# Will this change to a Trainium2 kernel pass its check?

The kernel runs 3 model parts in a row (w2v, aftf, olmo1) on the 8 cores of one Trainium2 chip. It is written with Tile and Bass and kept as a source tree under src/, which a build step joins into one file. The check builds it, runs it in the instruction-level simulator with the race detector on, and compares the outputs with a reference. The source before the change passes.

## The change

~~~diff
--- a/src/aftf/mix.py
+++ b/src/aftf/mix.py
@@ -10,13 +10,13 @@
     for k in range(8):
         step = nc.tensor.matmul(ps, lhsT=a[w][:, k, :], rhs=x[:, k], start=k == 0 and bias_row is None, stop=k == 7)
     return ps, s.pe.tick(step)
-def flip(K, s, bank, src, dst, ready):
-    nc, ps = K.nc, K.A.half(bank)
+def flip(K, s, ps, src, dst, ready):
+    nc = K.nc
     s.pe.wait(ready)
     for r in range(4):
         step = nc.tensor.transpose(ps[:, 128 * r : 128 * r + 128], src[:, 128 * r : 128 * r + 128], K.A["ident"][:, :])
     s.dve.wait(s.pe.tick(step))
-    return s.dve.tick(nc.vector.tensor_copy(dst[:, :, :], ps[:, 0:512].rearrange("p (r f) -> p r f", r=4)))
+    return s.dve.tick(nc.vector.tensor_copy(dst[:, :, :], ps.rearrange("p (r f) -> p r f", r=4)))
 def weigh(K, s, bank, src, ready):
     nc = K.nc
     s.pe.wait(ready)
@@ -37,15 +37,15 @@
         v, full = project(K, s, 1, "wv2")
         s.dve.wait(full, heavy)
         both = s.dve.tick(nc.vector.scalar_tensor_tensor(out=hvT[:, :], in0=v, scalar=vec[:, BV : BV + 1], in1=heT[:, :], op0=ALU.add, op1=ALU.mult))
-        he = flip(K, s, 4, heT, heN, heavy)
+        he = flip(K, s, a.half(3)[:, 0:512], heT, heN, heavy)
         q, full = project(K, s, 2, "wq2")
         s.act.wait(full)
         gate = s.act.tick(nc.scalar.activation(out=sig[:, :], in_=q, func=ACTF.Sigmoid, bias=vec[:, BQ : BQ + 1], scale=1.0))
-        hv = flip(K, s, 5, hvT, hvN, both)
-        s.dve.wait(weigh(K, s, 6, heN, he))
-        part = s.dve.tick(nc.vector.reciprocal(rden[:, :], a.bank(6)))
-        s.dve.wait(weigh(K, s, 7, hvN, hv), part)
-        part = s.dve.tick(nc.vector.tensor_tensor(out=rden[:, :], in0=rden[:, :], in1=a.bank(7), op=ALU.mult))
+        hv = flip(K, s, a.half(3)[:, 512:1024], hvT, hvN, both)
+        s.dve.wait(weigh(K, s, 4, heN, he))
+        part = s.dve.tick(nc.vector.reciprocal(rden[:, :], a.bank(4)))
+        s.dve.wait(weigh(K, s, 5, hvN, hv), part)
+        part = s.dve.tick(nc.vector.tensor_tensor(out=rden[:, :], in0=rden[:, :], in1=a.bank(5), op=ALU.mult))
         s.dve.wait(part, gate)
         dst = a["mix2_s"][:, :, :].rearrange("p s (h i) -> p h s i", h=2)
         for h in range(2):
@@ -53,6 +53,6 @@
             step = nc.vector.tensor_tensor(out=dst[:, h], in0=two(rden), in1=two(sig), op=ALU.mult)
         s.dve.tick(step)
         s.last(s.pe, a["x1_d"], a["wk2"], a["wv2"], a["wq2"], a["bkrow"], a["ones"], a["ident"], a["nearT"])
-        s.last(s.dve, heT, hvT, sig, heN, hvN, rden, a["mix2_s"], vec, m, *a.pair)
+        s.last(s.dve, heT, hvT, sig, heN, hvN, rden, a["mix2_s"], vec, m, *a.pair[0:3])
         s.last(s.act, heT, sig, vec, m, a.pair[1])
 
--- a/src/aftf/near.py
+++ b/src/aftf/near.py
@@ -13,7 +13,7 @@
             s.pool.wait(ready)
             masked.append(s.pool.tick(nc.gpsimd.affine_select(out=diag, in_=diag, pattern=[[-1, 128]], compare_op=ALU.is_ge, fill=0.0, base=0, channel_multiplier=1)))
         for r in range(4):
-            ps = a.half(6 + r % 2)
+            ps = a.half(4 + r % 2)
             s.pe.wait(*masked, *emptied[r - 2 : r - 1])
             for t in range(r, 4):
                 step = nc.tensor.transpose(ps[:, 128 * t : 128 * t + 128], pos[:, t, 128 * r : 128 * r + 128], a["ident"][:, :])
@@ -21,5 +21,5 @@
             emptied.append(s.dve.tick(nc.vector.tensor_copy(nearT[:, r, 128 * r : 512], ps[:, 128 * r : 512])))
         s.last(s.pe, pos, a["ident"])
         s.last(s.act, m)
-        s.last(s.dve, nearT, a.pair[3])
+        s.last(s.dve, nearT, a.pair[2])
 
--- a/src/common/mlp.py
+++ b/src/common/mlp.py
@@ -3,41 +3,56 @@
 def chunks(T):
     n = 8 if 8 * T <= 512 else 4
     return [(r, n) for r in range(0, 8, n)]
-def up(K, p, tiles=range(4)):
-    nc, a = K.nc, K.A
-    h, w, hid, T = a[p.hd], a[p.wup], a[p.hid], p.T
-    steps = [(j, r0, nr) for j in tiles for r0, nr in chunks(T)]
-    used = a.pair[0 : (min(len(steps), 4) + 1) // 2]
-    with section(K, "up_" + p.hid) as s:
-        gelus = []
-        for i, (j, r0, nr) in enumerate(steps):
-            ps = a.bank(i % 4)[:, 0 : nr * T]
-            s.pe.wait(*gelus[i - 4 : i - 3])
+class Banks:
+    def __init__(self, K, s):
+        self.K, self.s, self.i, self.emptied = K, s, 0, []
+    def take(self, n):
+        self.s.pe.wait(*self.emptied[-2:-1] if self.i > 1 else ())
+        self.i += 1
+        return self.K.A.bank(6 + (self.i - 1) % 2)[:, 0:n]
+    def give(self, mark):
+        self.emptied.append(mark)
+        return mark
+def up(K, s, p, banks, tiles):
+    nc, a, T = K.nc, K.A, p.T
+    h, w, hid = a[p.hd], a[p.wup], a[p.hid]
+    for j in tiles:
+        for r0, nr in chunks(T):
+            ps = banks.take(nr * T)
             for k in range(8):
                 cols = h[:, r0 : r0 + nr, T * k : T * k + T]
                 mm = nc.tensor.matmul(ps, lhsT=w[:, k, 128 * j : 128 * j + 128], rhs=cols, start=k == 0, stop=k == 7)
             s.act.wait(s.pe.tick(mm))
-            b = a[p.vec][:, p.bup + j : p.bup + j + 1]
-            gelus.append(s.act.tick(nc.scalar.activation(out=hid[:, j, r0 * T : r0 * T + nr * T], in_=ps, func=ACTF.Gelu_apprx_tanh, bias=b)))
-        s.last(s.pe, h, w)
-        s.last(s.act, hid, a[p.vec], *used)
-def down(K, p, tiles=range(8)):
-    nc, a = K.nc, K.A
-    w, hid, out, T = a[p.wdn], a[p.hid], a[p.ps], p.T
-    steps = [(j, r0, nr) for j in tiles for r0, nr in chunks(T)]
-    used = a.pair[2 : 2 + (min(len(steps), 4) + 1) // 2]
-    with section(K, "down_" + p.hid) as s:
-        emptied = []
-        for i, (j, r0, nr) in enumerate(steps):
-            ps = a.bank(4 + i % 4)[:, 0 : nr * T]
-            s.pe.wait(*emptied[i - 4 : i - 3])
+            b, out = a[p.vec][:, p.bup + j : p.bup + j + 1], hid[:, j, r0 * T : r0 * T + nr * T]
+            banks.give(s.act.tick(nc.scalar.activation(out=out, in_=ps, func=ACTF.Gelu_apprx_tanh, bias=b)))
+            yield
+def down(K, s, p, banks, tiles):
+    nc, a, T = K.nc, K.A, p.T
+    w, hid, out = a[p.wdn], a[p.hid], a[p.ps]
+    s.pe.wait(*banks.emptied[-1:])
+    for j in tiles:
+        for r0, nr in chunks(T):
+            ps = banks.take(nr * T)
             for k in range(4):
                 mm = nc.tensor.matmul(ps, lhsT=w[:, k, 128 * j : 128 * j + 128], rhs=hid[:, k, r0 * T : r0 * T + nr * T], start=k == 0, stop=k == 3)
-            e, copy = ((s.dve, nc.vector.tensor_copy), (s.act, nc.scalar.copy))[i % 2]
+            e, copy = ((s.dve, nc.vector.tensor_copy), (s.act, nc.scalar.copy))[banks.i % 2]
             e.wait(s.pe.tick(mm))
-            dst, src = out[:, r0 : r0 + nr, T * j : T * j + T], ps.rearrange("p (s t) -> p s t", t=T)
-            emptied.append(e.tick(copy(dst, src)))
-        s.last(s.pe, w, hid)
-        for e in (s.dve, s.act):
-            s.last(e, out, *used)
+            banks.give(e.tick(copy(out[:, r0 : r0 + nr, T * j : T * j + T], ps.rearrange("p (s t) -> p s t", t=T))))
+            yield
+def run(K, p, ups=(), downs=(), beside=None, loads=()):
+    a = K.A
+    with section(K, f"mlp_{p.hid}_{len(ups)}{len(downs)}") as s:
+        banks, other = Banks(K, s), beside and beside(K, s)
+        for n, steps in ((2, up(K, s, p, banks, ups)), (1, down(K, s, p, banks, downs))):
+            for i, _ in enumerate(steps):
+                if banks.i == 1:
+                    K.stream.put(K, s, loads, (s.pe, 1))
+                for _ in range(n if other else 0):
+                    other.step()
+        if other:
+            other.close()
+        s.last(s.pe, *([a[p.hd], a[p.wup]] if ups else []), *([a[p.wdn]] if downs else []), a[p.hid])
+        s.last(s.act, a[p.hid], *([a[p.vec]] if ups else []), a.pair[3], *([a[p.ps]] if downs else []))
+        if downs:
+            s.last(s.dve, a[p.ps], a.pair[3])
 
--- a/src/common/section.py
+++ b/src/common/section.py
@@ -16,7 +16,8 @@
                 self.engine.wait_ge(clock.sem, n)
 class Section:
     def __init__(self, nc, sems, done):
-        self.done, self.at_end = done, []
+        self.done, self.at_end, self.loads = done, [], {}
+        self.sp = Clock(nc.sync, None)
         self.clocks = [Clock(getattr(nc, e), s) for e, s in zip(ENGINES, sems)]
         self.pe, self.act, self.dve, self.pool = self.clocks
     def free(self, mark, *tensors):
--- a/src/common/stream.py
+++ b/src/common/stream.py
@@ -1,20 +1,23 @@
-from src.common.section import whole
+from src.common.section import section, whole
 RING = 4
 class Stream:
     def __init__(self, tc):
         self.ring = [tc.alloc_semaphore(f"load{i}") for i in range(RING)]
         self.turn = 0
+    def put(self, K, s, loads, *marks):
+        s.sp.wait(*marks)
+        for tensor, dst, src in loads:
+            sem = self.ring[self.turn % RING]
+            n = s.loads.get(sem.num, 0)
+            if self.turn >= RING:
+                K.nc.sync.wait_ge(sem, n)
+            s.loads[sem.num] = n + 16
+            K.nc.sync.dma_start(out=dst, in_=src).then_inc(sem, 16)
+            s.done.setdefault((sem, n + 16), []).append(whole(tensor))
+            self.turn += 1
     def issue(self, K, name, loads):
-        done, count = {}, [0] * RING
-        with K.tc.tile_critical(name="load_" + name, done=done):
-            for tensor, dst, src in loads:
-                i = self.turn % RING
-                if self.turn >= RING:
-                    K.nc.sync.wait_ge(self.ring[i], count[i])
-                count[i] += 16
-                K.nc.sync.dma_start(out=dst, in_=src).then_inc(self.ring[i], 16)
-                done.setdefault((self.ring[i], count[i]), []).append(whole(tensor))
-                self.turn += 1
+        with section(K, "load_" + name) as s:
+            self.put(K, s, loads)
 def folded(K, name, src, k=8):
     t = K.A[name]
     return t, whole(t), K.ins[src][:, :].rearrange("(p k) n -> p k n", k=k)
--- a/src/olmo1/plan.py
+++ b/src/olmo1/plan.py
@@ -3,8 +3,8 @@
 GATE_AT = (0, 46, 86, 70)
 DOWN_AT = (26, 34, 181, 143)
 PLAN = {
-    **{f"gate{i}": (GATE_AT[i] * KB, (128, 2, 8, 256), BF16, (6, 6, 12, 13)[i], 16) for i in range(4)},
-    **{f"upw{i}": (GATE_AT[i] * KB + 8 * KB, (128, 2, 8, 256), BF16, (6, 6, 12, 13)[i], 16) for i in range(4)},
+    **{f"gate{i}": (GATE_AT[i] * KB, (128, 2, 8, 256), BF16, (8, 9, 12, 13)[i], 16) for i in range(4)},
+    **{f"upw{i}": (GATE_AT[i] * KB + 8 * KB, (128, 2, 8, 256), BF16, (8, 9, 12, 13)[i], 16) for i in range(4)},
     **{f"dn{i}": (DOWN_AT[i] * KB, (128, 8, 2, 256), BF16, (15, 15, 14, 14)[i], 17) for i in range(4)},
     "z3_s": (67 * KB, (128, 16, 32), BF16, 15, 16),
     "z3_d": (135 * KB, (128, 8, 512), BF16, 15, 16),
--- a/src/schedule.py
+++ b/src/schedule.py
@@ -26,58 +26,52 @@
     load_(K, "first", load.first(K))
     load.vectors(K)
     consts.make(K)
-    load_(K, "second", load.second(K) + aftf_load.early(K))
-    load.biases(K)
-    aftf_load.vectors(K)
-    olmo1_load.vectors(K)
     with exchange.round_of(K, 8, "h0_d0", "h0_d1", "mixA_d", "mixB_d", "hA_d", "hB_d", "pA_d", "x1_d"):
+        w2v_enter.run(K, 0)
+        load.cast(K)
         for b in range(2):
-            w2v_enter.run(K, b)
             project.columns(K, w2v_enter.COLUMNS[b])
-            exchange.gather(K, a[f"h0_d{b}"][:, :, :], a[f"h0_s{b}"][:, :, :].rearrange("p k t -> p (k t)"))
+            gather_rows(K, f"h0_d{b}", f"h0_s{b}")
+            if b == 0:
+                w2v_enter.run(K, 1)
+        qkv.run(K, 0)
+        qkv.run(K, 1, load.second(K) + aftf_load.early(K))
+        load.biases(K)
         load.residual(K)
-        qkv.run(K, 0)
-        qkv.run(K, 1)
         attend.run(K, w2v.A, (0, 1))
-        exchange.scatter(K, a["mixA_d"][:, :, :], a["mixA_s"][:, :, :])
-        attend.run(K, w2v.B, (0,))
+        scatter(K, "mixA_d", "mixA_s")
+        aftf_load.vectors(K)
+        olmo1_load.vectors(K)
         aftf_load.biases(K)
         project.run(K, A)
         project.columns(K, A)
-        exchange.gather(K, a["hA_d"][:, :, :], a["hA_s"][:, :, :].rearrange("p k t -> p (k t)"))
-        attend.run(K, w2v.B, (1,))
-        exchange.scatter(K, a["mixB_d"][:, :, :], a["mixB_s"][:, :, :])
-        mlp.up(K, A)
-        load_(K, "olmo1_0", olmo1_load.gate_up(K, 0) + olmo1_load.gate_up(K, 1))
-        mlp.down(K, A)
-        exchange.scatter(K, a["pA_d"][:, :, :], a["pA_s"][:, :, :])
+        gather_rows(K, "hA_d", "hA_s")
+        mlp.run(K, A, range(4), range(8), beside=lambda K, s: attend.Attend(K, s, w2v.B, (0, 1)))
+        scatter(K, "pA_d", "pA_s")
+        scatter(K, "mixB_d", "mixB_s")
+        near.run(K)
         project.run(K, B)
+        finish.run(K, A)
+        load_(K, "aftf_late", aftf_load.late(K) + olmo1_load.gate_up(K, 0))
+        enter.run(K, a["yA"])
         project.columns(K, B)
-        exchange.gather(K, a["hB_d"][:, :, :], a["hB_s"][:, :, :].rearrange("p k t -> p (k t)"))
-        near.run(K)
-        load_(K, "aftf_late", aftf_load.late(K))
-        finish.run(K, A)
-        enter.run(K, a["yA"])
-        mlp.up(K, B, (0, 1))
+        gather_rows(K, "hB_d", "hB_s")
         project.columns(K, aftf_groups.ENTER)
-        exchange.gather(K, a["x1_d"][:, :, :], a["x1_s"][:, :, :].rearrange("p k t -> p (k t)"))
-    mlp.up(K, B, (2, 3))
+        gather_rows(K, "x1_d", "x1_s")
+    mlp.run(K, B, range(4), loads=olmo1_load.gate_up(K, 1))
     with exchange.round_of(K, 5, "y0_root", "mix2_d", "h2_d", "p2_d", "pB_d"):
+        mix.run(K)
+        scatter(K, "mix2_d", "mix2_s")
         stores.send_stripes(K, a["y0_root"], w2v.A.stripes, a["yA"])
-        mlp.down(K, B, (0, 1))
-        mix.run(K)
-        exchange.scatter(K, a["mix2_d"][:, :, :], a["mix2_s"][:, :, :])
-        mlp.down(K, B, (2, 3, 4))
+        mlp.run(K, B, downs=(0, 1, 2, 3, 4))
         project.run(K, C)
-        mlp.down(K, B, (5, 6))
+        mlp.run(K, B, downs=(5, 6))
         project.columns(K, C)
-        exchange.gather(K, a["h2_d"][:, :, :], a["h2_s"][:, :, :].rearrange("p k t -> p (k t)"))
-        mlp.down(K, B, (7,))
-        exchange.scatter(K, a["pB_d"][:, :, :], a["pB_s"][:, :, :])
-        load_(K, "olmo1_2", olmo1_load.gate_up(K, 2) + olmo1_load.gate_up(K, 3))
-        mlp.up(K, C)
-        mlp.down(K, C)
-        exchange.scatter(K, a["p2_d"][:, :, :], a["p2_s"][:, :, :])
+        gather_rows(K, "h2_d", "h2_s")
+        mlp.run(K, B, downs=(7,))
+        scatter(K, "pB_d", "pB_s")
+        mlp.run(K, C, range(4), range(8), loads=olmo1_load.gate_up(K, 2) + olmo1_load.gate_up(K, 3))
+        scatter(K, "p2_d", "p2_s")
     with exchange.round_of(K, 3, "y0_root", "y1_root", "z3_d"):
         finish.run(K, B)
         load_(K, "olmo1_4", olmo1_load.down(K, 0) + olmo1_load.down(K, 1) + olmo1_load.down(K, 2) + olmo1_load.down(K, 3))
@@ -89,7 +83,7 @@
         stores.send_stripes(K, a["y1_root"], ((0, 1), (256, 1)), a["y2"])
     down.selector(K)
     with exchange.round_of(K, 6, "res3", "hid3_d0", "hid3_d1", "hid3_d2", "hid3_d3", "y2_root"):
-        exchange.scatter(K, a["res3"][:, :, :], a["y2c"][:, :, :])
+        scatter(K, "res3", "y2c")
         for q in range(4):
             gateup.quarter(K, q)
             exchange.gather(K, a[f"hid3_d{q}"][:, :, :], a[f"hid3_s{q}"][:, :, :].rearrange("p j t -> p (j t)"))
@@ -98,4 +92,8 @@
         down.run(K)
         stores.send_columns(K, a["y2_root"], a["y3"])
     stores.store(K, 2, a["y2_root"])
+def gather_rows(K, dst, src):
+    exchange.gather(K, K.A[dst][:, :, :], K.A[src][:, :, :].rearrange("p k t -> p (k t)"))
+def scatter(K, dst, src):
+    exchange.scatter(K, K.A[dst][:, :, :], K.A[src][:, :, :])
 
--- a/src/w2v/attend.py
+++ b/src/w2v/attend.py
@@ -10,25 +10,32 @@
         stop = min(end, (q // 256 + 1) * 256)
         yield q - g.spans[b][0], q // 256, q % 256 // 32, (stop - q) // 32
         q = stop
-def run(K, g, blocks):
-    a, todo = K.A, [u for b in blocks for u in units(g, b)]
-    n = len(todo)
-    ends = {sum(u[0] <= b for u in todo): b for b in blocks}
-    with section(K, f"attend{g.name}{blocks[0]}") as s:
-        exps, scaled, flipped, copied = [], [], [], []
-        for i in range(n + 5):
-            if i < n:
-                exps.append(weigh(K, s, g, todo[i], i, exps[i - 2 : i - 1], flipped[i - 4 : i - 3]))
-            if 0 <= i - 1 < n:
-                scaled.append(scale(K, s, i - 1, exps[i - 1]))
-            if 0 <= i - 3 < n:
-                flipped.append(flip(K, s, i - 3, scaled[i - 3], copied[i - 5 : i - 4]))
-            if 0 <= i - 4 < n:
-                copied.append(copy(K, s, todo[i - 4], i - 4, flipped[i - 4]))
-            if i - 4 in ends:
-                mix(K, s, g, ends[i - 4], copied[i - 6 : i - 4])
+class Attend:
+    def __init__(self, K, s, g, blocks):
+        self.K, self.s, self.g, self.blocks, self.i = K, s, g, blocks, 0
+        self.todo = [u for b in blocks for u in units(g, b)]
+        self.ends = {sum(u[0] <= b for u in self.todo): b for b in blocks}
+        self.exps, self.scaled, self.flipped, self.copied, self.mixed = [], [], [], [], []
+    def step(self):
+        K, s, g, i, n, copied = self.K, self.s, self.g, self.i, len(self.todo), self.copied
+        if i < n:
+            self.exps.append(weigh(K, s, g, self.todo[i], i, self.exps[i - 2 : i - 1], self.flipped[i - 4 : i - 3]))
+        if 0 <= i - 1 < n:
+            self.scaled.append(scale(K, s, i - 1, self.exps[i - 1]))
+        if 0 <= i - 4 < n:
+            copied.append(copy(K, s, self.todo[i - 4], i - 4, self.flipped[i - 4]))
+        if 0 <= i - 3 < n:
+            self.flipped.append(flip(K, s, i - 3, self.scaled[i - 3], copied[-1:]))
+        if i - 4 in self.ends:
+            self.mixed.append(mix(K, s, g, self.ends[i - 4], copied[i - 6 : i - 4], self.mixed[-1:]))
+        self.i += 1
+        return self.i < n + 5
+    def close(self):
+        while self.step():
+            pass
+        s, g, a, blocks = self.s, self.g, self.K.A, self.blocks
         s.last(s.pe, a["q" + g.name], a["kT"], a["v"], a["ident"], *(a[f"p{i}"] for i in range(4)), *(a[f"pT{2 * b + e}"] for b in blocks for e in range(2)))
-        s.last(s.dve, a[f"mix{g.name}_s"], a["att1"], a.pair[2], a.pair[3])
+        s.last(s.dve, a[f"mix{g.name}_s"], a["att1"], a.pair[2])
         s.last(s.act, a.pair[0], a.pair[1], a.pair[2])
 def weigh(K, s, g, unit, i, pair_free, p_free):
     nc, a = K.nc, K.A
@@ -52,7 +59,7 @@
     s.dve.wait(s.dve.tick(nc.vector.reciprocal(st[:, 2:3], st[:, 1:2])))
     return s.dve.tick(nc.vector.tensor_scalar(out=p[:, :], in0=p[:, :], scalar1=st[:, 2:3], scalar2=None, op0=ALU.mult))
 def flip(K, s, i, ready, bank_free):
-    nc, p, ps = K.nc, K.A[f"p{i % 4}"], K.A.half(4 + i % 2)
+    nc, p, ps = K.nc, K.A[f"p{i % 4}"], K.A.half(4)
     s.pe.wait(ready, *bank_free)
     for r in range(5):
         step = nc.tensor.transpose(ps[:, 128 * r : 128 * r + 128], p[:, 128 * r : 128 * r + 128], K.A["ident"][:, :])
@@ -60,17 +67,17 @@
 def copy(K, s, unit, i, ready):
     nc, a = K.nc, K.A
     b, e, _, c = unit
-    cols = a.half(4 + i % 2)[:, 0:640].rearrange("p (r t) -> p r t", r=5)
+    cols = a.half(4)[:, 0:640].rearrange("p (r t) -> p r t", r=5)
     clock, put = (s.dve, nc.vector.tensor_copy) if i % 4 == 3 else (s.act, nc.scalar.copy)
     clock.wait(ready)
     if e is None:
         put(a[f"pT{2 * b}"][:, :, c : c + 64], cols[:, :, 0:64])
         return clock.tick(put(a[f"pT{2 * b + 1}"][:, :, c : c + 64], cols[:, :, 64:128]))
     return clock.tick(put(a[f"pT{2 * b + e}"][:, :, c : c + 128], cols))
-def mix(K, s, g, b, ready):
+def mix(K, s, g, b, ready, bank_free):
     nc, a, n = K.nc, K.A, g.spans[b][1]
-    out = a.pair[3][:, b, 0:n]
-    s.pe.wait(*ready)
+    out = a.bank(5)[:, 0:n]
+    s.pe.wait(*ready, *bank_free)
     for r in range(5):
         for e in range(2):
             rows = slice(64 * e, 64 * e + 64)
@@ -80,5 +87,8 @@
         dst = a[f"mix{g.name}_s"][:, s0 : s0 + ns, 32 * h : 32 * h + 32]
         src = out[:, c : c + 32 * ns].rearrange("p (s i) -> p s i", i=32)
         step = nc.vector.tensor_copy(dst, src)
-    s.dve.tick(step)
+    return s.dve.tick(step)
+def run(K, g, blocks):
+    with section(K, f"attend{g.name}{blocks[0]}") as s:
+        Attend(K, s, g, blocks).close()
 
--- a/src/w2v/groups.py
+++ b/src/w2v/groups.py
@@ -7,5 +7,5 @@
         T=g.mine, mix=f"mix{n}_d", w="wo1", x="x" + n, z="zg", h=f"h{n}_s", scratch="stg1", row="AB".index(n), vec="vec1", gain=GM, bias=BM, eps=EPS,
         after="bd1", bank=bank, hd=f"h{n}_d", wup="wup1", hid="hid" + n, bup=BUP, wdn="wdn1", ps=f"p{n}_s", pd=f"p{n}_d", y="y" + n, all=f"y{n}_all",
     )
-GROUP = {"A": names(A, 0), "B": names(B, 4)}
+GROUP = {"A": names(A, 0), "B": names(B, 0)}
 
--- a/src/w2v/load.py
+++ b/src/w2v/load.py
@@ -22,7 +22,8 @@
     for name, c, n in (("g_a", GA, 8), ("b_a", BA, 8), ("b_q", BQ, 1), ("b_k", BK, 1), ("b_v", BV, 1), ("g_m", GM, 8), ("b_m", BM, 8)):
         nc.scalar.dma_start(out=s[:, c : c + n], in_=i["w2v_" + name][:].rearrange("(p k) -> p k", k=n))
     nc.scalar.dma_start(out=s[:, BUP : BUP + 4], in_=i["w2v_b_up"][:].rearrange("(j p) -> p j", p=128), allow_slow_non_contiguous=True)
-    nc.gpsimd.tensor_copy(K.A["vec1"][:, 0:39], s[:, 0:39])
+def cast(K):
+    K.nc.gpsimd.tensor_copy(K.A["vec1"][:, 0:39], K.A["vec1_b"][:, 0:39])
 def biases(K):
     nc, i, a = K.nc, K.ins, K.A
     nc.scalar.dma_start(out=a["bo1"][:, :], in_=i["w2v_b_o"][:].unsqueeze(0).broadcast_to([96, 1024]))
--- a/src/w2v/plan.py
+++ b/src/w2v/plan.py
@@ -8,15 +8,15 @@
     "wk1": (123 * KB, (128, 8, 128), BF16, 0, 1),
     "wv1": (125 * KB, (128, 8, 128), BF16, 0, 1),
     "vT": (190 * KB, (128, 640), BF16, 1, 1),
-    "qA": (46 * KB, (128, 512), BF16, 1, 5),
-    "qB": (47 * KB, (128, 768), BF16, 1, 5),
-    "kT": (48 * KB + 512, (128, 1280), BF16, 1, 5),
-    "v": (51 * KB, (128, 10, 128), BF16, 1, 5),
-    "p0": (54 * KB, (128, 640), BF16, 2, 5),
-    "p1": (54 * KB + 1280, (128, 640), BF16, 2, 5),
-    "p2": (54 * KB + 2560, (128, 640), BF16, 2, 5),
-    "p3": (54 * KB + 3840, (128, 640), BF16, 2, 5),
-    **{f"pT{i}": ((164, 181)[i // 2] * KB + 4480 * (i % 2), (128, 5, 448), BF16, 2, 5) for i in range(4)},
+    "qA": (46 * KB, (128, 512), BF16, 1, 6),
+    "qB": (47 * KB, (128, 768), BF16, 1, 6),
+    "kT": (48 * KB + 512, (128, 1280), BF16, 1, 6),
+    "v": (51 * KB, (128, 10, 128), BF16, 1, 6),
+    "p0": (54 * KB, (128, 640), BF16, 2, 6),
+    "p1": (54 * KB + 1280, (128, 640), BF16, 2, 6),
+    "p2": (54 * KB + 2560, (128, 640), BF16, 2, 6),
+    "p3": (54 * KB + 3840, (128, 640), BF16, 2, 6),
+    **{f"pT{i}": ((0, 181)[i // 2] * KB + 4480 * (i % 2), (128, 5, 448), BF16, 2, 6) for i in range(4)},
     "wo1": (70 * KB, (128, 8, 1024), BF16, 0, 7),
     "wup1": (86 * KB, (128, 8, 512), BF16, 0, 9),
     "wdn1": (94 * KB, (128, 4, 1024), BF16, 0, 11),
@@ -46,7 +46,7 @@
     "bd1": (68 * KB, (96, 1024), BF16, 0, 13),
     "st1": (62 * KB + 512, (128, 2, 16), F32, 0, 1),
     "stg1": (197 * KB + 768, (128, 2, 16), F32, 4, 13),
-    "att1": (63 * KB, (128, 20, 4), F32, 2, 5),
+    "att1": (63 * KB, (128, 20, 4), F32, 2, 6),
     "zg": (64 * KB, (96, 1024), BF16, 4, 7),
 }
 
--- a/src/w2v/qkv.py
+++ b/src/w2v/qkv.py
@@ -4,11 +4,12 @@
 from src.w2v.load import BK, BQ, BV
 def parts(h, k):
     return h[:, :, 80 * k : 80 * k + 64], h[:, :, 80 * k + 64 : 80 * k + 80]
-def run(K, b):
+def run(K, b, loads=()):
     nc, a = K.nc, K.A
     h, vec, kT, v = a[f"h0_d{b}"], a["vec1"], a["kT"], a["v"]
     with section(K, f"qkv{b}") as s:
         vT = biased(K, s, a["vT"], 0, a.pair[0], BV, s.pe.tick(columns(K, a.pair[0], "wv1", h)))
+        K.stream.put(K, s, loads, vT)
         biased(K, s, kT, BLOCK * b, a.pair[1], BK, s.pe.tick(columns(K, a.pair[1], "wk1", h)))
         queries(K, s, b, s.pe.tick(columns(K, a.pair[2], "wq1", h)))
         s.pe.wait(vT)
~~~

## Review

The change moves PSUM banks, SBUF placements, loads and the order of src/schedule.py. Which files lie under src/, so that the placement, section and stream code can be opened?

~~~text
$ wc -l src/*
    1 src/NAME
    3 src/aftf/config.py
   14 src/aftf/enter.py
    7 src/aftf/groups.py
   22 src/aftf/load.py
   57 src/aftf/mix.py
   24 src/aftf/near.py
   37 src/aftf/plan.py
  206 src/build.py
   28 src/common/arena.py
   15 src/common/consts.py
   21 src/common/context.py
   37 src/common/exchange.py
   16 src/common/finish.py
   42 src/common/mlp.py
   16 src/common/norms.py
   37 src/common/project.py
   38 src/common/section.py
   11 src/common/stores.py
   23 src/common/stream.py
    5 src/common/types.py
    6 src/main.py
    2 src/olmo1/config.py
   26 src/olmo1/down.py
   31 src/olmo1/enter.py
   22 src/olmo1/gateup.py
   15 src/olmo1/load.py
   22 src/olmo1/plan.py
  100 src/schedule.py
    8 src/shards.py
   83 src/w2v/attend.py
   22 src/w2v/config.py
   15 src/w2v/enter.py
   10 src/w2v/groups.py
   33 src/w2v/load.py
   51 src/w2v/plan.py
   44 src/w2v/qkv.py
 1150 total
~~~

The listing gave every file of src/, with src/common/section.py at 38 lines. How does a section order its clocks, wait on semaphores, and release tensors to Tile?

~~~text
$ cat -n src/common/section.py | sed -n '1,38p'
1	from contextlib import contextmanager
2	ENGINES = ("tensor", "scalar", "vector", "gpsimd")
3	def whole(t):
4	    return t[tuple(slice(None) for _ in t.shape)]
5	class Clock:
6	    def __init__(self, engine, sem):
7	        self.engine, self.sem, self.n, self.seen = engine, sem, 0, {}
8	    def tick(self, step):
9	        step.then_inc(self.sem, 1)
10	        self.n += 1
11	        return self, self.n
12	    def wait(self, *marks):
13	        for clock, n in marks:
14	            if self.seen.get(clock, 0) < n:
15	                self.seen[clock] = n
16	                self.engine.wait_ge(clock.sem, n)
17	class Section:
18	    def __init__(self, nc, sems, done):
19	        self.done, self.at_end = done, []
20	        self.clocks = [Clock(getattr(nc, e), s) for e, s in zip(ENGINES, sems)]
21	        self.pe, self.act, self.dve, self.pool = self.clocks
22	    def free(self, mark, *tensors):
23	        self.done.setdefault((mark[0].sem, mark[1]), []).extend(map(whole, tensors))
24	    def last(self, clock, *tensors):
25	        self.at_end.append((clock, tensors))
26	    def close(self):
27	        for clock, tensors in self.at_end:
28	            self.free((clock, clock.n), *tensors)
29	        for c in self.clocks:
30	            if c.n:
31	                self.done.setdefault((c.sem, c.n), [])
32	@contextmanager
33	def section(K, name):
34	    done = {}
35	    with K.nc.named_scope(name), K.tc.tile_critical(name=name, done=done):
36	        s = Section(K.nc, K.sems, done)
37	        yield s
38	        s.close()
~~~

Section.close files in done the last tick of each engine that ticked, and Clock.n starts at 0 in each section. Which lines of src/common give the arena that the sections use?

~~~text
$ grep -rnE . src/common/arena.py
1:from src.common.types import BF16, F32
2:SIZE = 205 * 1024
3:PAIRS = 4
4:def width(shape, dtype):
5:    n = 4 if dtype == F32 else 2
6:    for d in shape[1:]:
7:        n *= d
8:    return n
9:def check(plan):
10:    rows = [(o, o + width(s, t), a, b, n) for n, (o, s, t, a, b) in plan.items()]
11:    for i, (lo, hi, a, b, n) in enumerate(rows):
12:        assert hi <= SIZE and lo % 32 == 0, f"{n} ends at {hi}"
13:        for lo2, hi2, a2, b2, n2 in rows[:i]:
14:            assert hi <= lo2 or hi2 <= lo or b < a2 or b2 < a, f"{n} and {n2} share bytes in stages {max(a, a2)}..{min(b, b2)}"
15:class Arena:
16:    def __init__(self, nc, slab, plan):
17:        check(plan)
18:        base = nc.lookup_mloc(slab).addr
19:        self.t = {n: nc.alloc_sbuf_tensor_at(n, list(s), t, offset=base + o) for n, (o, s, t, _, _) in plan.items()}
20:        for name, shape in (("y0_root", [1280, 1024]), ("y1_root", [512, 1024]), ("y2_root", [256, 2048])):
21:            self.t[name] = nc.dram_tensor(name, shape, BF16)
22:        self.pair = [nc.alloc_psum_tensor(f"pair{i}", [128, 2, 512], F32) for i in range(PAIRS)]
23:    def __getitem__(self, name):
24:        return self.t[name]
25:    def bank(self, i):
26:        return self.pair[i // 2][:, i % 2, :]
27:    def half(self, i):
28:        return self.pair[i // 2][:, i % 2, :].bitcast(BF16)
~~~

arena.py lines 9 to 14 compare bytes only between plan entries whose stage ranges meet; half(3) is bank 3, in pair[1]. What does src/w2v/plan.py place, where and for which stages?

~~~text
$ cat -n src/w2v/plan.py | sed -n '1,51p'
1	from src.common.types import BF16, F32
2	KB = 1024
3	PLAN = {
4	    **{f"xe{b}": ((155 + 2 * b) * KB, (80, 1024), BF16, 0, 0) for b in range(2)},
5	    **{f"h0_s{b}": (159 * KB + 1280 * b, (128, 8, 80), BF16, 0, 1) for b in range(2)},
6	    **{f"h0_d{b}": (10 * KB * b, (128, 8, 640), BF16, 0, 1) for b in range(2)},
7	    "wq1": (121 * KB, (128, 8, 128), BF16, 0, 1),
8	    "wk1": (123 * KB, (128, 8, 128), BF16, 0, 1),
9	    "wv1": (125 * KB, (128, 8, 128), BF16, 0, 1),
10	    "vT": (190 * KB, (128, 640), BF16, 1, 1),
11	    "qA": (46 * KB, (128, 512), BF16, 1, 5),
12	    "qB": (47 * KB, (128, 768), BF16, 1, 5),
13	    "kT": (48 * KB + 512, (128, 1280), BF16, 1, 5),
14	    "v": (51 * KB, (128, 10, 128), BF16, 1, 5),
15	    "p0": (54 * KB, (128, 640), BF16, 2, 5),
16	    "p1": (54 * KB + 1280, (128, 640), BF16, 2, 5),
17	    "p2": (54 * KB + 2560, (128, 640), BF16, 2, 5),
18	    "p3": (54 * KB + 3840, (128, 640), BF16, 2, 5),
19	    **{f"pT{i}": ((164, 181)[i // 2] * KB + 4480 * (i % 2), (128, 5, 448), BF16, 2, 5) for i in range(4)},
20	    "wo1": (70 * KB, (128, 8, 1024), BF16, 0, 7),
21	    "wup1": (86 * KB, (128, 8, 512), BF16, 0, 9),
22	    "wdn1": (94 * KB, (128, 4, 1024), BF16, 0, 11),
23	    "xA": (102 * KB, (64, 1024), F32, 0, 8),
24	    "xB": (106 * KB, (96, 1024), F32, 0, 13),
25	    "xAb": (110 * KB, (64, 1024), BF16, 0, 1),
26	    "xBb": (112 * KB, (96, 1024), BF16, 0, 1),
27	    "mixA_s": (114 * KB, (128, 8, 64), BF16, 2, 4),
28	    "mixA_d": (115 * KB, (128, 8, 64), BF16, 0, 4),
29	    "mixB_s": (116 * KB, (128, 8, 96), BF16, 3, 7),
30	    "mixB_d": (117 * KB + 512, (128, 8, 96), BF16, 0, 7),
31	    "hA_s": (121 * KB, (128, 8, 64), BF16, 4, 6),
32	    "hB_s": (122 * KB, (128, 8, 96), BF16, 7, 9),
33	    "hA_d": (127 * KB, (128, 8, 512), BF16, 0, 6),
34	    "hB_d": (143 * KB, (128, 8, 768), BF16, 0, 9),
35	    "hidA": (155 * KB, (128, 4, 512), BF16, 6, 6),
36	    "hidB": (159 * KB, (128, 4, 768), BF16, 9, 11),
37	    "pA_s": (165 * KB, (128, 8, 512), BF16, 6, 8),
38	    "pA_d": (173 * KB, (128, 8, 512), BF16, 0, 8),
39	    "pB_s": (181 * KB, (128, 8, 768), BF16, 11, 13),
40	    "pB_d": (143 * KB, (128, 8, 768), BF16, 11, 13),
41	    "yA": (193 * KB, (64, 1024), BF16, 8, 10),
42	    "yB": (195 * KB, (96, 1024), BF16, 13, 14),
43	    "vec1_b": (199 * KB, (128, 40), BF16, 0, 0),
44	    "vec1": (197 * KB, (128, 40), F32, 0, 13),
45	    "bo1": (66 * KB, (96, 1024), BF16, 0, 1),
46	    "bd1": (68 * KB, (96, 1024), BF16, 0, 13),
47	    "st1": (62 * KB + 512, (128, 2, 16), F32, 0, 1),
48	    "stg1": (197 * KB + 768, (128, 2, 16), F32, 4, 13),
49	    "att1": (63 * KB, (128, 20, 4), F32, 2, 5),
50	    "zg": (64 * KB, (96, 1024), BF16, 4, 7),
51	}
~~~

w2v/plan.py line 19 puts pT0 and pT1 at 164 KB today; the change moves them to 0, spanning 2 times 4480 bytes, where h0_d0 (line 6) sits for stages 0 to 1. The gate0 and gate1 rows now begin at stages 8 and 9 instead of 6. Which banks do weigh, flip, copy and mix use in src/w2v/attend.py, and on which marks do they wait?

~~~text
$ cat -n src/w2v/attend.py | sed -n '33,83p'
33	def weigh(K, s, g, unit, i, pair_free, p_free):
34	    nc, a = K.nc, K.A
35	    b, e, q0, _ = unit
36	    q, kT, ps, p, st = a["q" + g.name], a["kT"], a.pair[i % 2], a[f"p{i % 4}"], a["att1"][:, i, :]
37	    s.pe.wait(*pair_free)
38	    for half in range(2):
39	        c = BLOCK * b + 320 * half
40	        for e1 in (0, 1) if e is None else (e,):
41	            rows = slice(64 * e1, 64 * e1 + 64)
42	            out, cols = (ps[rows, half, 0:320], slice(q0, q0 + 64)) if e is None else (ps[:, half, 0:320], slice(q0, q0 + 128))
43	            step = nc.tensor.matmul(out, lhsT=q[rows, cols], rhs=kT[rows, c : c + 320], start=True, stop=True)
44	    s.dve.wait(s.pe.tick(step))
45	    top = s.dve.tick(nc.vector.tensor_reduce(out=st[:, 0:1], in_=ps[:, :, 0:320], axis=AX.XY, op=ALU.max, negate=True))
46	    s.act.wait(top, *p_free)
47	    out = p[:, :].rearrange("p (h c) -> p h c", h=2)
48	    return s.act.tick(nc.scalar.activation(out=out, in_=ps[:, :, 0:320], func=ACTF.Exp, bias=st[:, 0:1], scale=1.0, accum_out=st[:, 1:2]))
49	def scale(K, s, i, ready):
50	    nc, p, st = K.nc, K.A[f"p{i % 4}"], K.A["att1"][:, i, :]
51	    s.dve.wait(ready)
52	    s.dve.wait(s.dve.tick(nc.vector.reciprocal(st[:, 2:3], st[:, 1:2])))
53	    return s.dve.tick(nc.vector.tensor_scalar(out=p[:, :], in0=p[:, :], scalar1=st[:, 2:3], scalar2=None, op0=ALU.mult))
54	def flip(K, s, i, ready, bank_free):
55	    nc, p, ps = K.nc, K.A[f"p{i % 4}"], K.A.half(4 + i % 2)
56	    s.pe.wait(ready, *bank_free)
57	    for r in range(5):
58	        step = nc.tensor.transpose(ps[:, 128 * r : 128 * r + 128], p[:, 128 * r : 128 * r + 128], K.A["ident"][:, :])
59	    return s.pe.tick(step)
60	def copy(K, s, unit, i, ready):
61	    nc, a = K.nc, K.A
62	    b, e, _, c = unit
63	    cols = a.half(4 + i % 2)[:, 0:640].rearrange("p (r t) -> p r t", r=5)
64	    clock, put = (s.dve, nc.vector.tensor_copy) if i % 4 == 3 else (s.act, nc.scalar.copy)
65	    clock.wait(ready)
66	    if e is None:
67	        put(a[f"pT{2 * b}"][:, :, c : c + 64], cols[:, :, 0:64])
68	        return clock.tick(put(a[f"pT{2 * b + 1}"][:, :, c : c + 64], cols[:, :, 64:128]))
69	    return clock.tick(put(a[f"pT{2 * b + e}"][:, :, c : c + 128], cols))
70	def mix(K, s, g, b, ready):
71	    nc, a, n = K.nc, K.A, g.spans[b][1]
72	    out = a.pair[3][:, b, 0:n]
73	    s.pe.wait(*ready)
74	    for r in range(5):
75	        for e in range(2):
76	            rows = slice(64 * e, 64 * e + 64)
77	            step = nc.tensor.matmul(out[rows, :], lhsT=a["v"][:, 5 * b + r, rows], rhs=a[f"pT{2 * b + e}"][:, r, 0:n], start=r == 0, stop=r == 4)
78	    s.dve.wait(s.pe.tick(step))
79	    for c, h, s0, ns in pieces(g, b):
80	        dst = a[f"mix{g.name}_s"][:, s0 : s0 + ns, 32 * h : 32 * h + 32]
81	        src = out[:, c : c + 32 * ns].rearrange("p (s i) -> p s i", i=32)
82	        step = nc.vector.tensor_copy(dst, src)
83	    s.dve.tick(step)
~~~

attend.py lines 36, 55, 63 and 72 show pairs 0 and 1 for weigh, banks 4 and 5 for flip and copy, and pair 3 for mix; the new flip waits on the newest copy, so one bank suffices there. Where do the docs describe tile_critical?

~~~text
$ grep -rnE tile_critical docs
(library or docs, not printed)
~~~

The grep pointed, among other places, to docs/trainium-docs/programming-models/02-tile.md lines 118 to 140, in the account of critical sections, whose bodies are raw Bass. What does that account say of done marks and semaphore values at entry?

~~~text
$ cat -n docs/trainium-docs/programming-models/02-tile.md | sed -n '78,157p'
(library or docs, not printed)
~~~

For sections with done=, lines 147 to 157 say that counts start from the section's entry, that Tile has a body instruction wait for earlier work on its own tensors, and that an increment of a listed semaphore waits for the former section's full count. What orders the transposes, copies and weigh matmuls in src/aftf/mix.py, where two flips will share bank 3?

~~~text
$ cat -n src/aftf/mix.py | sed -n '1,57p'
1	from src.aftf.config import BQ, BV
2	from src.common.section import section
3	from src.common.types import ACTF, ALU, AX
4	def project(K, s, bank, w, bias_row=None):
5	    nc, a = K.nc, K.A
6	    x = a["x1_d"][:, :, :].rearrange("p r (k h i) -> p k h r i", k=8, h=2)
7	    ps = a.bank(bank)
8	    if bias_row is not None:
9	        nc.tensor.matmul(ps, lhsT=bias_row, rhs=a["ones"][:, :], start=True, stop=False)
10	    for k in range(8):
11	        step = nc.tensor.matmul(ps, lhsT=a[w][:, k, :], rhs=x[:, k], start=k == 0 and bias_row is None, stop=k == 7)
12	    return ps, s.pe.tick(step)
13	def flip(K, s, bank, src, dst, ready):
14	    nc, ps = K.nc, K.A.half(bank)
15	    s.pe.wait(ready)
16	    for r in range(4):
17	        step = nc.tensor.transpose(ps[:, 128 * r : 128 * r + 128], src[:, 128 * r : 128 * r + 128], K.A["ident"][:, :])
18	    s.dve.wait(s.pe.tick(step))
19	    return s.dve.tick(nc.vector.tensor_copy(dst[:, :, :], ps[:, 0:512].rearrange("p (r f) -> p r f", r=4)))
20	def weigh(K, s, bank, src, ready):
21	    nc = K.nc
22	    s.pe.wait(ready)
23	    for r in range(4):
24	        cols = slice(128 * r, 512)
25	        step = nc.tensor.matmul(K.A.bank(bank)[:, cols], lhsT=src[:, r, :], rhs=K.A["nearT"][:, r, cols], start=r == 0, stop=r == 3, skip_group_check=True)
26	    return s.pe.tick(step)
27	def run(K):
28	    nc, a = K.nc, K.A
29	    vec, m = a["vec2"], a["negmax"]
30	    heT, hvT, sig, heN, hvN, rden = (a[n] for n in ("heT", "hvT", "sig", "heN", "hvN", "rden"))
31	    with section(K, "mix") as s:
32	        k, full = project(K, s, 0, "wk2", a["bkrow"][:, :])
33	        s.dve.wait(full)
34	        top = s.dve.tick(nc.vector.tensor_reduce(out=m[:, 4:5], in_=k, axis=AX.X, op=ALU.max, negate=True))
35	        s.act.wait(top)
36	        heavy = s.act.tick(nc.scalar.activation(out=heT[:, :], in_=k, func=ACTF.Exp, bias=m[:, 4:5], scale=1.0))
37	        v, full = project(K, s, 1, "wv2")
38	        s.dve.wait(full, heavy)
39	        both = s.dve.tick(nc.vector.scalar_tensor_tensor(out=hvT[:, :], in0=v, scalar=vec[:, BV : BV + 1], in1=heT[:, :], op0=ALU.add, op1=ALU.mult))
40	        he = flip(K, s, 4, heT, heN, heavy)
41	        q, full = project(K, s, 2, "wq2")
42	        s.act.wait(full)
43	        gate = s.act.tick(nc.scalar.activation(out=sig[:, :], in_=q, func=ACTF.Sigmoid, bias=vec[:, BQ : BQ + 1], scale=1.0))
44	        hv = flip(K, s, 5, hvT, hvN, both)
45	        s.dve.wait(weigh(K, s, 6, heN, he))
46	        part = s.dve.tick(nc.vector.reciprocal(rden[:, :], a.bank(6)))
47	        s.dve.wait(weigh(K, s, 7, hvN, hv), part)
48	        part = s.dve.tick(nc.vector.tensor_tensor(out=rden[:, :], in0=rden[:, :], in1=a.bank(7), op=ALU.mult))
49	        s.dve.wait(part, gate)
50	        dst = a["mix2_s"][:, :, :].rearrange("p s (h i) -> p h s i", h=2)
51	        for h in range(2):
52	            two = lambda t: t[:, 256 * h : 256 * h + 256].rearrange("p (s i) -> p s i", i=32)
53	            step = nc.vector.tensor_tensor(out=dst[:, h], in0=two(rden), in1=two(sig), op=ALU.mult)
54	        s.dve.tick(step)
55	        s.last(s.pe, a["x1_d"], a["wk2"], a["wv2"], a["wq2"], a["bkrow"], a["ones"], a["ident"], a["nearT"])
56	        s.last(s.dve, heT, hvT, sig, heN, hvN, rden, a["mix2_s"], vec, m, *a.pair)
57	        s.last(s.act, heT, sig, vec, m, a.pair[1])
~~~

mix.py line 44 makes the second flip wait on both alone, so its transposes into the upper half of bank 3 can run while DVE still copies the lower half. Do the docs treat a shared PSUM bank as a conflict on different bytes?

~~~text
$ grep -rnE '(same|one|different|2 ?KB?|shared?) (PSUM )?bank|PSUM bank|zero region|pending.zero|bank (conflict|collision)' docs
(library or docs, not printed)
~~~

The grep pointed to docs/trainium-docs/memories/02-psum.md lines 183 to 189, which say that PE writing and DVE reading one bank and quadrant at once collides whatever the bytes. Does that page say that the simulator or its race detector reports such an overlap?

~~~text
$ cat -n docs/trainium-docs/memories/02-psum.md | sed -n '180,225p'
(library or docs, not printed)
~~~

02-psum.md line 206 says that the simulator's race detector raises PsumBankConflict when two engines touch the same bank and quadrant and nothing orders them, even on different bytes, and mix.py line 44 lets the PE transposes pass on both, before the he copy's mark. Where does the library define that check?

~~~text
$ grep -rnE 'PsumBankConflict|psum_bank_conflict|PSUM_COLLISION|bank_conflict|bank conflict' lib/concourse
(library or docs, not printed)
~~~

The grep pointed to lib/concourse/race_detector.pyi lines 44 to 48, where the conflict class derives from a race condition. What accesses does that stub say the detector compares, and does it exempt disjoint columns or PE transposes?

~~~text
$ cat -n lib/concourse/race_detector.pyi | sed -n '1,79p'
(library or docs, not printed)
~~~

race_detector.pyi lines 44 to 49 exempt neither disjoint bytes nor transposes, so the bank 3 overlap counts. Does the check report a race on bank 3 inside the mix section?

## Verdict

1. The change moves PSUM banks, SBUF ranges, loads and schedule order. In mix.py both flips now use bank 3: heT in columns 0:512, hvT in 512:1024. Before, they used banks 4 and 5.
2. Marks in mix.py: DVE tick 1 is top (line 34), tick 2 is both (line 39), tick 3 is the he copy (lines 18-19, called at line 40). The hvT flip (line 44) makes PE wait on both, tick 2. PE waits for he first in weigh (lines 22, 45), after those transposes. So PE may write bank 3 while DVE still reads it. Between the instructions of a section's body Tile adds no waits (02-tile.md line 118).
3. Disjoint bytes do not help: race_detector.pyi lines 44-49 describe PsumBankConflict as two engines on one bank and quadrant with no order between them, and call byte overlap irrelevant. This should fire.
4. Attend: the new flip waits on the newest copy, mix on the former mix. Closed.
5. Banks.take waits for the drain two takes back; down starts after the last GELU. Closed.
6. pT0 and pT1 end at 8960 bytes, stages 2-6; h0_d0 ends at stage 1, gate0 starts at 8. Closed.
7. Transfers keep counts 8 and 5. Queue order across finish.py and stores.py was not opened; a deadlock there is unlikely.

Forecast: data race.

## The check

~~~text
tile_stack_w2v_aftf_olmo1.py: 35 modules, 1009 lines
E   concourse.bass_interp.WorkerRaceCondition: Worker process crashed during simulation: 1 (exit code 1), 2 (exit code 1), 3 (exit code 1), 4 (exit code 1), 5 (exit code 1), 6 (exit code 1), 7 (exit code 1), 8 (exit code 1)
E   Worker 1 raised bass_rust.PsumBankConflict: PSUM bank conflict (core 0): PE WRITE(pair1) and the earlier DVE READ(pair1) both use PSUM bank 3, partitions 0-31, and nothing orders them: the earlier instruction is DVE instruction #163 and engine PE is only synchronized with DVE instructions through #162. Two engines may not access one 2048-byte PSUM bank within the same 32-partition quadrant at the same time, reads included and whether or not their bytes overlap (here partitions 0-127 on DVE and 0-127 on PE): the bank is one single-ported RAM per partition and the hardware does not arbitrate. On trn2 the NEFF runs to completion and NRT reports TRAINIUM_NC_ERROR_TYPE_PSUM_COLLISION (NRT_EXEC_COMPLETED_WITH_ERR, code 1004), a colliding read can return corrupted data and a colliding Activation or DVE write is mostly dropped; measured for every pairing of a PE write, an Activation read or write and a DVE read or write in one block, clean across quadrants and across banks. Order the two with a semaphore wait, or put them on different banks. (neuron-cc's scheduler fences such pairs, in a
E   Prior Instruction I-1547 : DVE TensorCopy wait:S[steps_tensor]>=78 out=[dt.bfloat16@timed_kernel/heN_164_set:[[512, 128], [1, 512]]] in=[dt.bfloat16@pair1_set+1024:[[2048, 128], [1, 512]]]  update:S[steps_vector]++1 layer=timed_kernel/mix
E   Current Instruction I-1559 :  PE Matmult wait:S[steps_vector]>=113 out=[dt.bfloat16@pair1_set+1536:[[2048, 128], [1, 128]]] in=[dt.bfloat16@timed_kernel/ident_94_set:[[128, 128], [1, 128]], dt.bfloat16@timed_kernel/hvT_162_set:[[512, 128], [1, 128]]] start_tensor_calc=True stop_tensor_calc=True is_transpose=True tile_size=(128, 128) tile_position=(0, 0)  layer=timed_kernel/mix
E   Prior READ AP: PhysicalAccessPattern(ap=[[2048, 128], [1, 512]], offset=1024, dtype=dt.bfloat16, dynamic_ap_info=None, memref='pair1', memsetref='pair1_set', shape_register=None, bass_ap=None)
E   Current WRITE AP: PhysicalAccessPattern(ap=[[2048, 128], [1, 128]], offset=1536, dtype=dt.bfloat16, dynamic_ap_info=None, memref='pair1', memsetref='pair1_set', shape_register=None, bass_ap=None)
E   Prior Instruction Traceback:
E     File "test_sim_stack_w2v_aftf_olmo1.py", line 1161, in test_tile_stack_w2v_aftf_olmo1
E       _rtest()
E     File "test_sim_stack_w2v_aftf_olmo1.py", line 867, in test_tile_stack_w2v_aftf_olmo1
E       _ret = tile_stack_w2v_aftf_olmo1_kernel(tc, ins, outs)
E     File "src/main.py:6, in tile_stack_w2v_aftf_olmo1_kernel
E       schedule__run(tc, ins, outs)
E     File "src/schedule.py:22, in schedule__run
E       schedule__stages(K)
E     File "src/schedule.py:63, in schedule__stages
E       aftf_mix__run(K)
E     File "src/aftf/mix.py:40, in aftf_mix__run
E       he = aftf_mix__flip(K, s, a.half(3)[:, 0:512], heT, heN, heavy)
E     File "src/aftf/mix.py:19, in aftf_mix__flip
E       return s.dve.tick(nc.vector.tensor_copy(dst[:, :, :], ps.rearrange("p (r f) -> p r f", r=4)))
E   Current Instruction Traceback:
E     File "test_sim_stack_w2v_aftf_olmo1.py", line 1161, in test_tile_stack_w2v_aftf_olmo1
E       _rtest()
E     File "test_sim_stack_w2v_aftf_olmo1.py", line 867, in test_tile_stack_w2v_aftf_olmo1
E       _ret = tile_stack_w2v_aftf_olmo1_kernel(tc, ins, outs)
E     File "src/main.py:6, in tile_stack_w2v_aftf_olmo1_kernel
E       schedule__run(tc, ins, outs)
E     File "src/schedule.py:22, in schedule__run
E       schedule__stages(K)
E     File "src/schedule.py:63, in schedule__stages
E       aftf_mix__run(K)
E     File "src/aftf/mix.py:44, in aftf_mix__run
E       hv = aftf_mix__flip(K, s, a.half(3)[:, 512:1024], hvT, hvN, both)
E     File "src/aftf/mix.py:17, in aftf_mix__flip
E       step = nc.tensor.transpose(ps[:, 128 * r : 128 * r + 128], src[:, 128 * r : 128 * r + 128], K.A["ident"][:, :])
E   (The other workers' errors are in this exception's `raised`, and on stderr.)
1 failed
~~~

## Finding the cause

The check did report the race on bank 3: DVE instruction #163, the heN copy, against a PE transpose of hvT synchronized only through #162. Does ordering the second flip behind the he mark remove this conflict, and does the rest of the changed kernel then run clean?

The message names PsumBankConflict on bank 3, pair1: the PE transpose of src/aftf/mix.py line 17, called from line 44, writes byte columns next to those that the DVE copy of line 19, called from line 40, reads. PE is synchronized with DVE only through #162, one instruction before the copy #163. Line 44 passes both, DVE tick 2, while the copy carries tick 3, the mark he. PE meets he only later, in weigh. The change set this off by moving both flips from banks 4 and 5 into the two halves of a.half(3). The marks share the DVE clock, so waiting for he also covers both, and hvT is complete by then.

~~~diff
--- a/src/aftf/mix.py
+++ b/src/aftf/mix.py
@@ -41,7 +41,7 @@
         q, full = project(K, s, 2, "wq2")
         s.act.wait(full)
         gate = s.act.tick(nc.scalar.activation(out=sig[:, :], in_=q, func=ACTF.Sigmoid, bias=vec[:, BQ : BQ + 1], scale=1.0))
-        hv = flip(K, s, a.half(3)[:, 512:1024], hvT, hvN, both)
+        hv = flip(K, s, a.half(3)[:, 512:1024], hvT, hvN, he)
         s.dve.wait(weigh(K, s, 4, heN, he))
         part = s.dve.tick(nc.vector.reciprocal(rden[:, :], a.bank(4)))
         s.dve.wait(weigh(K, s, 5, hvN, hv), part)
~~~

The bank 3 conflict should disappear, since PE now waits for DVE tick 3 before the hvT transposes, and tick 3 follows both. No other hazard was found in the lines read, so the check likely passes; code after mix has not yet been simulated in this version.

~~~text
tile_stack_w2v_aftf_olmo1.py: 35 modules, 1009 lines
Relative error of output 0 in the simulator: 3.563e-03
Relative error of output 1 in the simulator: 4.766e-03
Relative error of output 2 in the simulator: 5.773e-03
1 passed
~~~

## Why

In src/aftf/mix.py the change put both flips into bank 3 of pair1, heT in columns 0:512 and hvT in 512:1024. The hvT transposes (line 17, called from line 44) waited for both, DVE tick 2, whereas the copy into heN that reads the bank (line 19, called from line 40) carries tick 3, the mark he. The check raised PsumBankConflict: PE was synchronized with DVE only through #162, and the copy was #163. Passing he instead of both at line 44 was the single edit, and the check then passed.

In this kernel, the second flip's wait on both held while the flips had banks 4 and 5 and failed when they shared bank 3; on that shared bank a wait on he, the earlier copy's own mark, held.

Read before the verdict: src/common/section.py:1-38, src/w2v/plan.py:1-51, src/w2v/attend.py:33-83, docs/trainium-docs/programming-models/02-tile.md:78-157, src/aftf/mix.py:1-57, docs/trainium-docs/memories/02-psum.md:180-225, lib/concourse/race_detector.pyi:1-79.
